# Will this change to a Trainium2 kernel pass its check?

The kernel runs 3 model parts in a row (ditl, santa, persimmon) on the 8 cores of one Trainium2 chip. It is written with Tile and Bass and kept as a source tree under src/, which a build step joins into one file. The check builds it, runs it in the instruction-level simulator with the race detector on, and compares the outputs with a reference. The source before the change passes.

## The change

~~~diff
--- a/src/common/consts.py
+++ b/src/common/consts.py
@@ -16,14 +16,14 @@
     ("square_db", (P, 8, 48), BF16, "d.out.b", "d.out.b", 156128),
     ("centred_dc", (P, 8, 32), F32, "d.out.b", "d.out.c", 180608),
     ("square_dc", (P, 8, 32), BF16, "d.out.b", "d.out.c", 203360),
-    ("centred_ea", (P, 8, 48), F32, "d.fin.a", "d.down.b", 120320),
-    ("square_ea", (P, 8, 48), BF16, "d.fin.a", "d.down.b", 121856),
-    ("centred_eb", (P, 8, 48), F32, "d.fin.b", "d.fin.b", 150144),
-    ("square_eb", (P, 8, 48), BF16, "d.fin.b", "d.fin.b", 72448),
-    ("centred_sa", (P, 16, 48), F32, "s.attn.a", "s.out.b", 100864),
-    ("square_sa", (P, 16, 48), BF16, "s.attn.a", "s.out.b", 125440),
-    ("centred_sb", (P, 16, 48), F32, "s.attn.b", "s.out.b", 191840),
-    ("square_sb", (P, 16, 48), BF16, "s.attn.b", "s.out.b", 103936),
+    ("centred_ea", (P, 8, 48), F32, "d.fin.a", "d.down.b", 121344),
+    ("square_ea", (P, 8, 48), BF16, "d.fin.a", "d.down.b", 15872),
+    ("centred_eb", (P, 8, 48), F32, "d.fin.b", "d.fin.b", 202080),
+    ("square_eb", (P, 8, 48), BF16, "d.fin.b", "d.fin.b", 148256),
+    ("centred_sa", (P, 16, 48), F32, "s.attn.a", "s.out.b", 191840),
+    ("square_sa", (P, 16, 48), BF16, "s.attn.a", "s.out.b", 133120),
+    ("centred_sb", (P, 16, 48), F32, "s.attn.b", "s.out.b", 100864),
+    ("square_sb", (P, 16, 48), BF16, "s.attn.b", "s.out.b", 151168),
     ("centred_p", (P, 16, 48), F32, "p.qkv", "p.qkv", 117760),
     ("square_p", (P, 16, 48), BF16, "p.qkv", "p.qkv", 39168),
     ("mean_8", (P, P), BF16, "start", "d.fin.b", 139296),
--- a/src/ditl/plan.py
+++ b/src/ditl/plan.py
@@ -46,8 +46,8 @@
     ("d_y_a", (P, 8, 48), BF16, "d.fin.a", "s.up.a", 195168),
     ("d_xn_b", (P, 3, 1024), BF16, "start", "start", 35360),
     ("d_mixed_b", (48, 8, 128), BF16, "start", "d.out.b", 154080),
-    ("d_hid_b", (P, 4, 384), BF16, "d.down.a", "d.fin.a", 117248),
-    ("d_part_b", (P, 8, 8, 48), BF16, "d.down.a", "d.down.b", 25120),
+    ("d_hid_b", (P, 4, 384), BF16, "d.down.a", "d.fin.a", 191840),
+    ("d_part_b", (P, 8, 8, 48), BF16, "d.down.a", "d.down.b", 113152),
     ("d_parts_b", (P, 8, 8, 48), BF16, "d.out.b", "d.fin.b", 129824),
     ("d_y_b", (P, 8, 48), BF16, "d.fin.b", "s.up.a", 65536),
     ("d_xn_c", (P, 2, 1024), BF16, "start", "start", 43008),
@@ -58,10 +58,10 @@
     ("d_ht_c", (P, 8, 32), BF16, "d.out.b", "d.out.c", 76224),
     ("d_h_c", (P, 8, 8, 32), BF16, "d.out.b", "d.down.b", 149792),
     ("d_mixed_c", (32, 8, 128), BF16, "start", "d.out.c", 182176),
-    ("d_hid_c", (P, 4, 256), BF16, "d.down.a", "d.down.b", 192672),
-    ("d_part_c", (P, 8, 8, 32), BF16, "d.down.a", "d.fin.b", 113152),
-    ("d_parts_c", (P, 8, 8, 32), BF16, "d.out.b", "s.attn.a", 83904),
-    ("d_y_c", (P, 8, 32), BF16, "d.fin.b", "s.up.b", 149632),
+    ("d_hid_c", (P, 4, 256), BF16, "d.down.a", "d.down.b", 119296),
+    ("d_part_c", (P, 8, 8, 32), BF16, "d.down.a", "d.fin.b", 163488),
+    ("d_parts_c", (P, 8, 8, 32), BF16, "d.out.b", "s.attn.a", 25120),
+    ("d_y_c", (P, 8, 32), BF16, "d.fin.b", "s.up.b", 104960),
     ("d_yrows0", (48, 1024), BF16, "s.up.a", "s.up.b", 102912),
     ("d_yrows1", (48, 1024), BF16, "s.up.a", "s.up.a", 133120),
     ("d_every0", (P, 3, 1024), BF16, "s.out.b", "s.up.b", 137344),
@@ -70,6 +70,7 @@
     ("d_mrow0", (P, 3, 128), BF16, "start", "d.attn.b", 119296),
     ("d_mrow1", (P, 3, 128), BF16, "start", "d.attn.b", 120064),
     ("d_v_bias", (P, 128), BF16, "d.mod", "d.attn.a", 73728),
+    ("d_probe", (1, 1), BF16, "d.down.a", "d.down.a", 85472),
     ("d_mt_a", (P, 8, 48), BF16, "d.out.a", "d.out.b", 73728),
     ("d_mt_b", (P, 8, 48), BF16, "d.out.b", "d.out.b", 80384),
     ("d_mt_c", (P, 8, 32), BF16, "d.out.b", "d.out.c", 82432),
--- a/src/ditl/run.py
+++ b/src/ditl/run.py
@@ -11,6 +11,8 @@
 from src.ditl import modulation
 from src.ditl import out as d_out
 from src.ditl.config import GROUPS as D_GROUPS
+from src.persimmon import load as p_load
+from src.persimmon.config import EARLY
 from src.santa import fold
 from src.santa import load as s_load
 from src.traffic import GROUPS as EXCHANGES
@@ -71,7 +73,7 @@
     env.loom.later("d.attn", d_attend.attend(env, p.roles, pool, p.scratch["d"]))
 def attention(p, name):
     if name == "a":
-        s_load.weight(p.env, "w_up")
+        s_load.up_weight(p.env)
     p.env.loom.until("d.attn.a" if name == "a" else "d.attn")
 def output(p, name):
     env, loom, roles, columns = p.env, p.env.loom, p.roles, p.d_columns
@@ -96,6 +98,9 @@
         loom.until("d.out.c", "d.up.a")
 def plan_mlp(p):
     env, loom, wide = p.env, p.env.loom, p.roles["wide"]
+    probe = env.nc.gpsimd.tensor_copy(env.take("d_probe")[:], env["d_h_c"][:1, 0, 0, :1])
+    env.stream.wait_for(probe.ins.name)
+    p_load.keys(env, EARLY)
     for name in "bc":
         loom.later(f"d.up.{name}", d_mlp.up(env, wide, p.plain if name == "b" else p.line, p.d[name]), after=(f"d.h.{name}", 8))
         loom.later(f"d.down.{name}", d_mlp.down(env, wide, p.d[name]), after=(f"d.up.{name}", 0))
--- a/src/persimmon/attend.py
+++ b/src/persimmon/attend.py
@@ -2,20 +2,23 @@
 from src.common.env import ACT, ALU, BF16, F32
 from src.common.geometry import P
 from src.common.linear import cost
+from src.common.loom import ACT as ON_ACT
+from src.common.loom import DVE, PE
 from src.persimmon.config import BLOCKS, CHUNK, FRAME, SCALE, SEQS
 X = mybir.AxisListType.X
-def flip_keys(env, banks, c):
-    nc, rows, half = env.nc, env[f"p_keys{c}"], CHUNK // 2
-    cols = env.take(f"p_keys{c}")
-    halves = [banks.next([P, half, BLOCKS, P], BF16) for _ in range(2)]
-    for b in range(CHUNK):
-        for block in range(BLOCKS):
-            nc.tensor.transpose(halves[b // half][:, b % half, block, :], rows[:, b, block, :], env["ident"][:])
-    nc.vector.tensor_copy(cols[:, :half, :, :], halves[0][:])
-    nc.scalar.copy(cols[:, half:, :, :], halves[1][:])
-    env.loom.side("dve", 0.7)
-    env.loom.side("act", 1.0)
-    yield cost(CHUNK * BLOCKS, P)
+def flip_keys(env, banks, chunks):
+    nc, half, turn = env.nc, CHUNK // 2, 0
+    for c in chunks:
+        keys = env[f"p_keys{c}"]
+        for at in (slice(0, half), slice(half, CHUNK)):
+            yield PE(cost(half * BLOCKS, P))
+            ps = banks.next([P, half, BLOCKS, P], BF16)
+            for b in range(half):
+                for block in range(BLOCKS):
+                    nc.tensor.transpose(ps[:, b, block, :], keys[:, at.start + b, block, :], env["ident"][:])
+            yield (DVE(0.7), ON_ACT(1.0))[turn % 2]
+            (nc.scalar.copy if turn % 2 else nc.vector.tensor_copy)(keys[:, at, :, :], ps[:])
+            turn += 1
 def pairs_of_q(env, banks):
     nc, out, v_cols = env.nc, env["p_q_pairs"], env.take("p_v_cols")
     for block in range(BLOCKS):
--- a/src/persimmon/config.py
+++ b/src/persimmon/config.py
@@ -9,6 +9,8 @@
 SCALE = 0.125
 TURNED = 16
 CHUNK = 6
+EARLY = range(6)
+LATE = range(6, SEQS // CHUNK)
 COLUMNS = (("persimmon_g_a", 16), ("persimmon_b_a", 16), ("persimmon_b_o", 2))
 SHARDS = {
     "persimmon_w_q": 1, "persimmon_b_q": 0, "persimmon_w_k": 1, "persimmon_b_k": 0, "persimmon_w_v": 1, "persimmon_b_v": 0,
--- a/src/persimmon/plan.py
+++ b/src/persimmon/plan.py
@@ -4,14 +4,14 @@
 TABLE = (
     ("p_rows", (P, 128), BF16, "start", "start", 83712),
     ("p_cols", (P, 34), F32, "start", "p.attn", 204384),
-    ("p_keys0", (P, 6, 2, 128), BF16, "s.out.b", "p.attn", 195936),
-    ("p_keys1", (P, 6, 2, 128), BF16, "s.out.b", "p.attn", 73728),
-    ("p_keys2", (P, 6, 2, 128), BF16, "s.out.b", "p.attn", 182176),
-    ("p_keys3", (P, 6, 2, 128), BF16, "s.out.b", "p.attn", 185696),
-    ("p_keys4", (P, 6, 2, 128), BF16, "s.out.b", "p.attn", 188768),
-    ("p_keys5", (P, 6, 2, 128), BF16, "s.out.b", "p.attn", 154272),
-    ("p_keys6", (P, 6, 2, 128), BF16, "s.out.b", "p.attn", 85504),
-    ("p_keys7", (P, 6, 2, 128), BF16, "s.out.b", "p.attn", 200544),
+    ("p_keys0", (P, 6, 2, 128), BF16, "d.down.a", "p.attn", 73728),
+    ("p_keys1", (P, 6, 2, 128), BF16, "d.down.a", "p.attn", 85504),
+    ("p_keys2", (P, 6, 2, 128), BF16, "d.down.a", "p.attn", 182176),
+    ("p_keys3", (P, 6, 2, 128), BF16, "d.down.a", "p.attn", 185696),
+    ("p_keys4", (P, 6, 2, 128), BF16, "d.down.a", "p.attn", 188768),
+    ("p_keys5", (P, 6, 2, 128), BF16, "d.down.a", "p.attn", 154272),
+    ("p_keys6", (P, 6, 2, 128), BF16, "s.up.a", "p.attn", 195936),
+    ("p_keys7", (P, 6, 2, 128), BF16, "s.up.a", "p.attn", 200544),
     ("p_v_past", (P, 48, 4, 64), BF16, "p.qkv", "p.attn", 40704),
     ("p_w_qkv", (P, 16, 3, 256), BF16, "s.up.a", "p.qkv", 157344),
     ("p_w_o0", (P, 8, 256), BF16, "p.qkv", "s.down.2", 65280),
--- a/src/persimmon/run.py
+++ b/src/persimmon/run.py
@@ -20,6 +20,7 @@
 def attention(p):
     env, work, pool = p.env, p.roles["late"], p.pool
     env.fill(4)
+    env.loom.until("s.down.0")
     collect(p, last=True, write=True, hold=(0, 1, 2))
     env.loom.settle("dve")
     p_attend.pairs_of_q(env, work)
--- a/src/program.py
+++ b/src/program.py
@@ -14,12 +14,12 @@
         banks = {
             "s1": (0, 1, 2), "s2": (3, 4, 5), "work": (4, 5), "pv": (6,), "pv_last": (0, 6), "wide": (0, 1, 2), "chain": (7,),
             "late": (4, 6, 7), "warm": (5,), "values": (6, 7), "early": (5,), "write": (2,),
-            "spare": (3,), "four": (4,), "six": (6,), "q_a": (4, 5), "q_b": (5, 3), "parts": (0, 1, 4), "up_a": (3, 7), "up_b": (0, 1, 3), "scores_a": (0, 1, 4), "scores_b": (0, 4), "turned": (6, 2), "keys_b": (0,), "out_a": (3,), "five": (5,), "out_b": (6,),
+            "spare": (3,), "four": (4,), "six": (6,), "q_a": (4, 5), "q_b": (5, 3), "parts": (0, 1, 4), "up_a": (3, 5), "up_b": (0, 1, 3), "scores_a": (0, 1, 4), "scores_b": (0, 4), "turned": (6, 2), "keys_b": (0,), "out_a": (3,), "five": (5,), "flip": (7,), "out_b": (6,),
         }
         self.roles = {name: Banks(arena, firsts, name) for name, firsts in banks.items()}
         self.scratch = {
             "d": {"w": Slots(arena, ("d_w0", "d_w1", "d_w2")), "mrow": Slots(arena, ("d_mrow0", "d_mrow1"))},
-            "s": {tag: Slots(arena, [f"s_{tag}{i}" for i in range(n)]) for tag, n in (("wr", 6), ("wc", 2))},
+            "s": {tag: Slots(arena, [f"s_{tag}{i}" for i in range(n)]) for tag, n in (("wr", 5), ("wc", 2))},
         }
         self.d_columns, self.s_columns, self.p_columns = (
             Columns(table, f"{tag}_rows", f"{tag}_cols") for table, tag in ((D_COLUMNS, "d"), (S_COLUMNS, "s"), (P_COLUMNS, "p"))
--- a/src/santa/load.py
+++ b/src/santa/load.py
@@ -7,6 +7,8 @@
     env.stream.load(w, q, (w[:, :, 2, :], _by_k(env, "w_k")), (w[:, :, 3, :], _by_k(env, "w_v")))
 def output_weight(env):
     env.stream.columns(env.take("s_w_o"), _by_k(env, "w_o"))
-def weight(env, name):
-    env.stream.paced(env.take(f"s_{name}"), _by_k(env, name))
+def up_weight(env):
+    env.stream.paced(env.take("s_w_up"), _by_k(env, "w_up"))
+def down_weight(env):
+    env.stream.columns(env.take("s_w_down"), _by_k(env, "w_down"))
 
--- a/src/santa/out.py
+++ b/src/santa/out.py
@@ -12,7 +12,7 @@
     yield f"s.attn.{g.name}"
     mixed = env[f"s_mt_{g.name}"]
     for i in range(PARTS):
-        own = env.take(f"s_opart_{g.name}{i}")
+        own = env.take(f"s_opart{i}")
         for m in range(M):
             ps, at = banks.next([P, g.cols]), (i * M + m) * P
             for h in range(HEADS):
@@ -28,7 +28,7 @@
     yield (free, 0)
     x, rounded = env["s_xf"][:, :, g.mine], env.take(f"s_xr_{g.name}")
     for i in range(PARTS):
-        yield (f"s.part.{g.name}{i}", 7)
+        yield (f"s.part.{g.name}{i}", 8 if g.name == "a" else 10)
         yield PE(cost(8, M * g.own))
         ps, ks = add_blocks(env, banks, f"s_oparts_{g.name}{i}", M * g.own), slice(i * M, i * M + M)
         yield DVE(1.1)
--- a/src/santa/plan.py
+++ b/src/santa/plan.py
@@ -3,42 +3,40 @@
 from src.common.geometry import P
 TABLE = (
     ("s_w_in", (P, 16, 4, 128), BF16, "d.mod", "d.down.a", 96768),
-    ("s_w_one", (P, 8, 4, 128), BF16, "d.out.c", "s.attn.a", 6144),
+    ("s_w_one", (P, 8, 4, 128), BF16, "d.out.c", "s.attn.a", 0),
     ("s_w_o", (P, 2, 2048), BF16, "d.mod", "s.attn.b", 16928),
     ("s_folding0", (P, 512), F32, "d.out.c", "d.down.a", 201312),
     ("s_folding1", (P, 512), F32, "d.out.c", "d.down.a", 80384),
-    ("s_q", (P, 2, 768), BF16, "d.fin.a", "s.out.a", 73728),
-    ("s_h1_a", (P, 8, 8, 48), BF16, "d.out.b", "s.attn.a", 0),
-    ("s_h1_b", (P, 8, 8, 48), BF16, "d.out.b", "s.attn.a", 156896),
-    ("s_opart_a0", (P, 8, 8, 48), BF16, "d.fin.b", "s.attn.b", 25120),
-    ("s_opart_a1", (P, 8, 8, 48), BF16, "d.fin.b", "s.attn.b", 195936),
-    ("s_opart_b0", (P, 8, 8, 48), BF16, "s.out.a", "s.out.b", 175328),
-    ("s_opart_b1", (P, 8, 8, 48), BF16, "s.out.a", "s.out.b", 0),
-    ("s_oparts_a0", (P, 8, 8, 48), BF16, "d.fin.b", "s.attn.b", 117760),
-    ("s_oparts_a1", (P, 8, 8, 48), BF16, "d.fin.b", "s.attn.b", 66304),
-    ("s_oparts_b0", (P, 8, 8, 48), BF16, "s.attn.a", "s.out.b", 169184),
-    ("s_oparts_b1", (P, 8, 8, 48), BF16, "s.attn.a", "s.out.b", 163040),
+    ("s_q", (P, 2, 768), BF16, "d.fin.a", "s.out.a", 29216),
+    ("s_h1_a", (P, 8, 8, 48), BF16, "d.out.b", "s.attn.a", 157344),
+    ("s_h1_b", (P, 8, 8, 48), BF16, "d.out.b", "s.attn.a", 8192),
+    ("s_opart0", (P, 8, 8, 48), BF16, "s.attn.a", "s.out.b", 66304),
+    ("s_opart1", (P, 8, 8, 48), BF16, "s.attn.a", "s.out.b", 175776),
+    ("s_oparts_a0", (P, 8, 8, 48), BF16, "d.fin.b", "s.attn.b", 195936),
+    ("s_oparts_a1", (P, 8, 8, 48), BF16, "d.fin.b", "s.attn.b", 117760),
+    ("s_oparts_b0", (P, 8, 8, 48), BF16, "s.attn.a", "s.out.b", 163488),
+    ("s_oparts_b1", (P, 8, 8, 48), BF16, "s.attn.a", "s.out.b", 169632),
     ("s_rows", (P, 128), BF16, "start", "start", 203360),
     ("s_cols", (P, 108), F32, "start", "s.up.b", 203872),
-    ("s_vec_bf", (P, 16), BF16, "d.mod", "d.out.c", 204352),
-    ("s_bias", (P, 4), F32, "d.out.b", "s.attn.a", 204320),
+    ("s_vec_bf", (P, 16), BF16, "d.mod", "d.out.c", 76736),
+    ("s_bias", (P, 4), F32, "d.out.b", "s.attn.a", 85440),
     ("s_w_up", (P, 16, 1024), BF16, "d.attn.a", "s.up.b", 32768),
     ("s_w_down", (P, 8, 2048), BF16, "s.up.a", "p.out", 0),
     ("s_k", (P, 768), BF16, "d.fin.a", "s.out.a", 137504),
     ("s_xf", (P, 16, 96), F32, "d.fin.a", "s.down.2", 77312),
     ("s_y", (P, 16, 96), BF16, "s.down.5", "s.down.2", 111104),
-    ("s_kv_own_a", (48, 2, 128), BF16, "d.fin.a", "d.fin.b", 88000),
-    ("s_kv_in_a", (P, 3, 2, 128), BF16, "d.out.b", "s.out.a", 191136),
-    ("s_n1_a", (P, 8, 48), BF16, "d.fin.a", "d.fin.b", 129056),
-    ("s_xr_a", (P, 16, 48), BF16, "s.attn.a", "s.out.b", 133120),
-    ("s_ht_a", (P, 16, 48), BF16, "s.attn.a", "s.up.a", 150144),
+    ("s_kv_own_a", (48, 2, 128), BF16, "d.fin.a", "d.fin.b", 129056),
+    ("s_kv_in_a", (P, 3, 2, 128), BF16, "d.out.b", "s.out.a", 83904),
+    ("s_n1_a", (P, 8, 48), BF16, "d.fin.a", "d.fin.b", 96768),
+    ("s_xr_a", (P, 16, 48), BF16, "s.attn.a", "s.out.b", 149632),
+    ("s_ht_a", (P, 16, 48), BF16, "s.attn.a", "s.up.a", 125440),
     ("s_h_a", (P, 8, 16, 48), BF16, "s.attn.a", "s.up.a", 88576),
     ("s_hid_a", (P, 8, 384), BF16, "s.out.a", "p.out", 126976),
     ("s_yrows0", (48, 2048), BF16, "p.attn", "s.down.2", 121344),
-    ("s_kv_own_b", (48, 2, 128), BF16, "d.fin.b", "s.out.a", 194208),
+    ("s_kv_own_b", (48, 2, 128), BF16, "d.fin.b", "s.out.a", 15872),
     ("s_kv_in_b", (P, 3, 2, 128), BF16, "d.out.b", "s.out.a", 14336),
-    ("s_n1_b", (P, 8, 48), BF16, "d.fin.b", "s.out.a", 15872),
-    ("s_xr_b", (P, 16, 48), BF16, "s.attn.b", "s.out.b", 151680),
+    ("s_n1_b", (P, 8, 48), BF16, "d.fin.b", "s.out.a", 103936),
+    ("s_xr_b", (P, 16, 48), BF16, "s.attn.b", "s.out.b", 134656),
     ("s_ht_b", (P, 16, 48), BF16, "s.attn.b", "s.up.b", 83712),
     ("s_h_b", (P, 8, 16, 48), BF16, "s.attn.a", "s.up.b", 105472),
     ("s_hid_b", (P, 8, 384), BF16, "s.up.b", "p.qkv", 88576),
@@ -47,9 +45,9 @@
     ("s_yrows3", (16, 2048), BF16, "s.down.2", "end", 8192),
     ("s_part_0", (P, 8, 16, 16), BF16, "s.down.5", "p.out", 107008),
     ("s_part_1", (P, 8, 16, 16), BF16, "s.down.5", "s.down.2", 102912),
-    ("s_kv_bias", (P, 2, 128), BF16, "d.fin.a", "d.fin.b", 156288),
-    ("s_mt_a", (P, 2, 8, 48), BF16, "d.fin.b", "s.out.a", 145184),
-    ("s_mt_b", (P, 2, 8, 48), BF16, "s.attn.a", "s.attn.b", 123904),
+    ("s_kv_bias", (P, 2, 128), BF16, "d.fin.a", "d.fin.b", 97536),
+    ("s_mt_a", (P, 2, 8, 48), BF16, "d.fin.b", "s.out.a", 143648),
+    ("s_mt_b", (P, 2, 8, 48), BF16, "s.attn.a", "s.attn.b", 202080),
     ("s_parts_0", (P, 8, 16, 16), BF16, "p.qkv", "p.attn", 94720),
     ("s_parts_1", (P, 8, 16, 16), BF16, "p.attn", "s.down.2", 133120),
     ("s_parts_2a", (P, 8, 8, 16), BF16, "p.attn", "s.down.2", 92672),
@@ -62,14 +60,13 @@
     ("s_every_1", (P, 1, 2048), BF16, "p.attn", "end", 165536),
     ("s_every_2", (P, 1, 2048), BF16, "p.attn", "end", 98816),
     ("s_probe", (1, 1), BF16, "s.up.a", "s.up.a", 73696),
-    ("s_wr0", (P, 768), BF16, "d.fin.b", "s.out.a", 103936),
-    ("s_wr1", (P, 768), BF16, "d.fin.b", "s.out.a", 192672),
-    ("s_wr2", (P, 768), BF16, "d.fin.b", "s.out.a", 153216),
-    ("s_wr3", (P, 768), BF16, "d.fin.b", "s.out.a", 146720),
-    ("s_wr4", (P, 768), BF16, "d.fin.b", "s.out.a", 151680),
-    ("s_wr5", (P, 768), BF16, "d.fin.b", "s.out.a", 202080),
-    ("s_wc0", (P, 768), BF16, "d.fin.b", "s.out.a", 143648),
-    ("s_wc1", (P, 768), BF16, "d.fin.b", "s.out.a", 154752),
+    ("s_wr0", (P, 768), BF16, "d.fin.b", "s.out.a", 146720),
+    ("s_wr1", (P, 768), BF16, "d.fin.b", "s.out.a", 100864),
+    ("s_wr2", (P, 768), BF16, "d.fin.b", "s.out.a", 151168),
+    ("s_wr3", (P, 768), BF16, "d.fin.b", "s.out.a", 145184),
+    ("s_wr4", (P, 768), BF16, "d.fin.b", "s.out.a", 102400),
+    ("s_wc0", (P, 768), BF16, "d.fin.b", "s.out.a", 123904),
+    ("s_wc1", (P, 768), BF16, "d.fin.b", "s.out.a", 152704),
 )
 def regions():
     return [Region(*row) for row in TABLE]
--- a/src/santa/project.py
+++ b/src/santa/project.py
@@ -48,5 +48,6 @@
         nc.scalar.activation(token_order(out, n), in_token_order(ps[:], n), ACT.Identity, bias=bias, scale=SCALE)
         env.loom.side("act", 0.5)
     weight, act = lambda k, m: env["s_w_one"][:, k, m, :], lambda k: env[f"s_h1_{g.name}"][:, :, k, :]
+    yield PE(0.0)
     yield from features_by_tokens(env, banks, weight, HALF, range(HEADS), act, g.cols, evacuate)
 
--- a/src/santa/run.py
+++ b/src/santa/run.py
@@ -1,13 +1,11 @@
-from itertools import chain
 from src.common.env import EXP_AND_LN
-from src.common.loom import braid
 from src.ditl import mlp as d_mlp
 from src.ditl.config import GROUPS as D_GROUPS
 from src.persimmon import attend as p_attend
 from src.persimmon import load as p_load
 from src.persimmon import out as p_out
 from src.persimmon import rows as p_rows
-from src.persimmon.config import CHUNK, SEQS
+from src.persimmon.config import EARLY, LATE
 from src.santa import attend as s_attend
 from src.santa import project
 from src.santa import load as s_load
@@ -43,11 +41,11 @@
     loom.chain("d.fin.b", _enter(p, "b"), after=("d.down.b", 9))
     loom.busy += 1
     _attend(p, "a", "turned", ())
+    loom.chain("p.flips", p_attend.flip_keys(env, roles["flip"], EARLY), after=("d.fin.a", 0), eager=False, low=True)
     loom.until("d.fin.b")
 def attention(p, name):
     env, loom, roles = p.env, p.env.loom, p.roles
     if name == "a":
-        p.flips = chain.from_iterable(p_attend.flip_keys(env, roles["work"], c) for c in range(SEQS // CHUNK))
         loom.chain("d.fin.c", d_mlp.finish(env, roles["five"], p.pool, p.d["c"]), after=("s.q.b", 0), eager=False, low=True)
         _attend(p, "b", "keys_b", (*s_attend.marks(p.s["a"]), "s.part.a1", "d.fin.c"))
         loom.chain("s.out.a", s_out.chain(env, roles["out_a"], p.pool, p.s_columns, p.s["a"], "s.q.b"), eager=3.0)
@@ -58,18 +56,17 @@
         loom.until("s.part.b1", "s.out.a")
         loom.chain("s.out.b", s_out.chain(env, roles["out_b"], p.pool, p.s_columns, p.s["b"], "s.out.a"), eager=3.0)
 def output(p, name):
-    if name == "b":
-        p_load.keys(p.env, range(SEQS // CHUNK))
     p.env.loom.until("s.attn.b" if name == "a" else "s.out.b")
 def up(p, name):
     env, loom, banks = p.env, p.env.loom, p.roles["write"]
     if name == "a":
         probe = env.nc.gpsimd.tensor_copy(env.take("s_probe")[:], env["s_h_b"][:1, 0, 0, :1])
         env.stream.wait_for(probe.ins.name)
-        s_load.weight(env, "w_down")
+        s_load.down_weight(env)
+        p_load.keys(env, LATE)
         p_load.weights(env)
         p_load.tables(env)
-        loom.later("s.up.b", braid(s_mlp.up(env, p.roles["up_b"], p.line, p.s["b"], p.s_columns.at["santa_b_up"][0]), p.flips), after=("s.up", 0))
+        loom.later("s.up.b", s_mlp.up(env, p.roles["up_b"], p.line, p.s["b"], p.s_columns.at["santa_b_up"][0]), after=("s.up", 0))
         env.fill(1)
         for i in range(2):
             d_mlp.write(env, banks, D_GROUPS[i], i)
@@ -77,9 +74,11 @@
         loom.until("s.up.a")
         return
     loom.mark("s.up")
+    loom.until("p.flips")
+    loom.chain("p.late", p_attend.flip_keys(env, p.roles["flip"], LATE), after=("s.up", 12), eager=False, low=True)
     loom.space(12)
     d_mlp.write(env, banks, D_GROUPS[2], 2)
-    loom.until("s.up.b")
+    loom.until("s.up.b", "p.late")
 def first_down(p):
     env, loom, wide, work = p.env, p.env.loom, p.roles["wide"], p.roles["late"]
     env.take("s_y")
~~~

## Review

The diff moves many tiles in four tables (consts.py and three plan tables), shortens the s_wr slots to five, raises the s.part waits to 8 and 10, and turns flip_keys into a chain on role flip. The question for this listing is where take, next, Slots, until, later, chain, wait_for, paced and columns are defined, so that the rules behind each hunk can be read.

~~~text
$ grep -rnE 'def (take|next|until|later|chain|space|side|settle|mark|wait_for|paced|columns|load|fill|add_blocks|keys|braid|features_by_tokens|cost|__getitem__|place|enter|phase|up_weight)\b|^class |"(flip|up_a|chain|write|five)"|d_probe|s_probe' src
src/ditl/first.py:22:def columns(env, banks, pool):
src/ditl/run.py:37:    p.columns_of_x, p.own_x = d_first.columns(env, wide, pool), d_first.own_columns(env, (p.roles["pv"], p.roles["chain"]))
src/ditl/run.py:80:        modulation.bias_through(env, roles["chain"], env["d_bias"][:, 3:7], lambda k, m: w_up[:, k, m * P : (m + 1) * P], 4, 3, up_bias)()
src/ditl/run.py:85:        chain_of("a", "chain", up_bias)
src/ditl/out.py:9:def chain(env, banks, pool, columns, g, bias=None):
src/common/pace.py:11:class Pace:
src/common/pace.py:59:    def take(self, stage, us, start):
src/common/line.py:3:class Line:
src/common/line.py:22:class Plain:
src/common/arena.py:8:class Region:
src/common/arena.py:29:class Arena:
src/common/arena.py:37:    def enter(self, stage):
src/common/arena.py:45:    def take(self, name):
src/common/arena.py:51:class Banks:
src/common/arena.py:54:    def next(self, shape, dtype=mybir.dt.float32):
src/common/arena.py:58:class Slots:
src/common/arena.py:61:    def next(self, shape=None, dtype=None):
src/common/loom.py:7:class Step:
src/common/loom.py:11:class Wait:
src/common/loom.py:14:class At:
src/common/loom.py:18:class Task:
src/common/loom.py:26:class Loom:
src/common/loom.py:31:    def later(self, scope, work, after=(), low=False):
src/common/loom.py:33:    def chain(self, scope, work, after=(), eager=True, low=False):
src/common/loom.py:42:    def mark(self, name):
src/common/loom.py:48:    def side(self, engine, us, start=None):
src/common/loom.py:107:    def until(self, *marks):
src/common/loom.py:112:    def space(self, us):
src/common/loom.py:117:    def fill(self, us):
src/common/loom.py:122:    def settle(self, engine, us=0.0):
src/common/loom.py:131:def braid(main, side, every=1):
src/common/geometry.py:6:class Group:
src/common/stream.py:6:class Stream:
src/common/stream.py:11:    def wait_for(self, name):
src/common/stream.py:13:    def load(self, tile, *parts, engine=None):
src/common/stream.py:18:    def paced(self, tile, source):
src/common/stream.py:38:    def columns(self, tile, source, width=512, cuts=None):
src/common/consts.py:40:def load(env):
src/common/columns.py:3:class Columns:
src/common/columns.py:11:    def load(self, env, engine=None):
(68 lines in all)
~~~

The listing put Region, Arena, Banks and Slots in src/common/arena.py at lines 8 to 61, and src/santa/plan.py feeds the rows of its table to Region. The question here is how take and a bank place a tile, and what happens when two live regions overlap.

~~~text
$ cat -n src/common/arena.py | sed -n '1,70p'
1	from dataclasses import dataclass
2	from concourse import bass, mybir
3	SBUF_BYTES = 200 * 1024
4	BANK_BYTES = 2048
5	BANKS = 8
6	ALIGN = 32
7	@dataclass(frozen=True)
8	class Region:
9	    name: str
10	    shape: tuple
11	    dtype: object
12	    first: str
13	    last: str
14	    at: int
15	    @property
16	    def bytes(self):
17	        n = mybir.dt.size(self.dtype)
18	        for extent in self.shape[1:]:
19	            n *= extent
20	        return -(-n // ALIGN) * ALIGN
21	def check_plan(regions, stages):
22	    when, placed = {s: i for i, s in enumerate(stages)}, []
23	    for r in regions:
24	        lo, hi, end = when[r.first], when[r.last], r.at + r.bytes
25	        assert lo <= hi and end <= SBUF_BYTES, r
26	        for other, a, b, x, y in placed:
27	            assert other != r.name and not (a < end and r.at < b and x <= hi and lo <= y), f"{r.name} meets {other}"
28	        placed.append((r.name, r.at, end, lo, hi))
29	class Arena:
30	    def __init__(self, tc, stack, regions, stages):
31	        self.regions = {r.name: r for r in regions}
32	        check_plan(regions, stages)
33	        self.when, self.now = {s: i for i, s in enumerate(stages)}, 0
34	        self.strays = set()
35	        self.sbuf = stack.enter_context(tc.tile_pool(name="arena", bufs=1))
36	        self.psum = stack.enter_context(tc.tile_pool(name="banks", bufs=1, space=bass.MemoryType.PSUM))
37	    def enter(self, stage):
38	        assert self.when[stage] >= self.now, f"{stage} comes too late"
39	        self.now = self.when[stage]
40	    def check(self, name):
41	        r = self.regions[name]
42	        if not self.when[r.first] <= self.now <= self.when[r.last]:
43	            stage = next(s for s, i in self.when.items() if i == self.now)
44	            self.strays.add(f"{name} lives {r.first}..{r.last}, used in {stage}")
45	    def take(self, name):
46	        self.check(name)
47	        r = self.regions[name]
48	        return self.sbuf.tile(list(r.shape), r.dtype, name=name, offset=r.at)
49	    def bank(self, first, shape, dtype, name):
50	        return self.psum.tile(shape, dtype, name=name, offset=first * BANK_BYTES)
51	class Banks:
52	    def __init__(self, arena, firsts, name):
53	        self.arena, self.firsts, self.name, self.turn = arena, firsts, name, 0
54	    def next(self, shape, dtype=mybir.dt.float32):
55	        first = self.firsts[self.turn % len(self.firsts)]
56	        self.turn += 1
57	        return self.arena.bank(first, shape, dtype, self.name)
58	class Slots:
59	    def __init__(self, arena, names):
60	        self.arena, self.names, self.turn = arena, names, 0
61	    def next(self, shape=None, dtype=None):
62	        r = self.arena.regions[self.names[self.turn % len(self.names)]]
63	        self.arena.check(r.name)
64	        self.turn += 1
65	        return self.arena.sbuf.tile(list(shape or r.shape), dtype or r.dtype, name=r.name, offset=r.at)
~~~

The first listing put until, space, side, chain and mark in src/common/loom.py, and the diff adds chains p.flips and p.late, PE(0.0) and a wait on s.up with second number 12. The question is what the second number in after means.

~~~text
$ cat -n src/common/loom.py | sed -n '1,80p'
1	from dataclasses import dataclass
2	WARM_FROM = 2.0
3	HOP = 0.06
4	SLACK = 0.35
5	EAGER = {"pe": 0.3, "dve": 0.8, "act": 0.8, "pool": 0.8}
6	@dataclass(frozen=True)
7	class Step:
8	    engine: str
9	    us: float
10	@dataclass(frozen=True)
11	class Wait:
12	    us: float
13	@dataclass(frozen=True)
14	class At:
15	    time: float
16	PE, DVE, ACT, POOL = (lambda us, engine=engine: Step(engine, us) for engine in ("pe", "dve", "act", "pool"))
17	@dataclass
18	class Task:
19	    scope: str
20	    work: object
21	    after: tuple
22	    chain: bool
23	    eager: bool | float = True
24	    ready: float = 0.0
25	    step: object = None
26	class Loom:
27	    def __init__(self, nc, warm):
28	        self.nc, self.warm, self.tasks, self.reached = nc, warm, [], {}
29	        self.t = dict.fromkeys(("pe", "dve", "act", "pool"), 0.0)
30	        self.busy = 0
31	    def later(self, scope, work, after=(), low=False):
32	        self._add(Task(scope, work, after, False), low)
33	    def chain(self, scope, work, after=(), eager=True, low=False):
34	        self._add(Task(scope, work, after, True, eager), low)
35	    def _add(self, task, low=False):
36	        task.ready, task.low = self.t["pe"], low
37	        rank = lambda e: (e.low, not e.chain)
38	        at = sum(rank(e) <= rank(task) for e in self.tasks)
39	        self.tasks.insert(at, task)
40	        if task.chain:
41	            self._resume(task)
42	    def mark(self, name):
43	        self.reached[name] = max(self.reached.get(name, 0.0), self.t["pe"])
44	    def due(self, mark, us):
45	        return mark in self.reached and self.t["pe"] >= self.reached[mark] + us
46	    def spend(self, us):
47	        self.t["pe"] += us
48	    def side(self, engine, us, start=None):
49	        self.t[engine] = max(self.t[engine], (self.t["pe"] if start is None else start) + HOP) + us
50	    def _start(self, task):
51	        mark, us = task.after or (None, 0)
52	        if mark is not None and mark not in self.reached:
53	            return None
54	        slack = SLACK if task.step and task.step.engine == "pe" else 0.0
55	        ready = max(task.ready + slack, self.reached[mark] + us if mark else 0.0)
56	        return max(self.t[task.step.engine if task.step else "pe"], ready)
57	    def _resume(self, task):
58	        while True:
59	            with self.nc.named_scope(task.scope):
60	                item = next(task.work, None)
61	            if item is None:
62	                self.tasks.remove(task)
63	                self.reached[task.scope] = max(task.ready, self.t["pe"]) if not task.chain else task.ready
64	                return
65	            if isinstance(item, Wait):
66	                task.ready += item.us
67	            elif isinstance(item, str):
68	                self.reached[item] = task.ready if task.chain else self.t["pe"]
69	            elif isinstance(item, (tuple, At)):
70	                if isinstance(item, At):
71	                    task.ready = item.time
72	                else:
73	                    task.after = item
74	                task.step = None
75	                return
76	            else:
77	                break
78	        task.step = item if isinstance(item, Step) else None
79	        if task.step is None:
80	            self.t["pe"] += item
~~~

Arena.take and Banks.next place a tile at a fixed offset (arena.py 45-57), check_plan refuses two regions that overlap in both bytes and stages (line 27), and the loom's second number in after is a time added to a mark (lines 52-55). Those lines did not show until, space and fill, which the diff uses around p.flips and s.up.a; what do these emit while a chain holds a bank?

~~~text
$ cat -n src/common/loom.py | sed -n '80,150p'
80	            self.t["pe"] += item
81	            task.ready = self.t["pe"]
82	    def _pick(self, force=False):
83	        best = None
84	        for task in self.tasks:
85	            start = self._start(task)
86	            if start is None:
87	                continue
88	            lead = EAGER[task.step.engine] if task.eager is True and task.step else float(task.eager)
89	            key = start - (lead if task.chain and task.step else 0.0)
90	            if best is None or key < best[0] - 1e-9:
91	                best = (key, start, task)
92	        if best:
93	            return best[1:]
94	        assert not force or self.tasks
95	        return (self.t["pe"], self.tasks[0]) if force else None
96	    def _advance(self, start, task):
97	        task.after = ()
98	        engine = task.step.engine if task.step else "pe"
99	        idle = start - self.t["pe"]
100	        if engine == "pe" and idle > WARM_FROM and not self.busy:
101	            self.warm(idle - WARM_FROM / 2)
102	        self.t[engine] = start
103	        if task.step:
104	            self.t[engine] = start + task.step.us
105	            task.ready = start + task.step.us + HOP
106	        self._resume(task)
107	    def until(self, *marks):
108	        for mark in marks:
109	            while mark not in self.reached:
110	                assert self.tasks, f"nothing reaches {mark}"
111	                self._advance(*self._pick(force=True))
112	    def space(self, us):
113	        end = self.t["pe"] + us
114	        while self.t["pe"] < end and (found := self._pick()) and found[0] < end:
115	            self._advance(*found)
116	        return end - self.t["pe"]
117	    def fill(self, us):
118	        us = self.space(us)
119	        if us > WARM_FROM and not self.busy:
120	            self.warm(us - WARM_FROM / 2)
121	        self.t["pe"] += max(0.0, us)
122	    def settle(self, engine, us=0.0):
123	        self.side(engine, us)
124	        self.fill(max(0.0, self.t[engine] + HOP - self.t["pe"]))
125	    def follow(self, scope, work):
126	        self.chain(scope, work)
127	        self.until(scope)
128	    def wait(self, mark, us):
129	        self.until(mark)
130	        self.fill(self.reached[mark] + us - self.t["pe"])
131	def braid(main, side, every=1):
132	    for i, item in enumerate(main):
133	        yield item
134	        if i % every == every - 1:
135	            extra = next(side, None)
136	            if extra is not None:
137	                yield extra
138	    yield from side
~~~

until, space and fill advance tasks in a time order, and lines 101 and 120 of loom.py can issue warm between two steps of a chain when the idle time passes 2.0 and busy is not set. Role up_a moves from bank 7 to bank 5, and program.py gives warm bank 5 too. Where is warm defined, who raises and lowers busy, and which callers use roles up_a, values, late, write and chain?

~~~text
$ grep -rnE 'warm|busy|up_a"|"flip"|"values"|"late"|"chain"|"write"|"early"|"five"|"q_a"|"q_b"|"parts"' src
src/ditl/run.py:37:    p.columns_of_x, p.own_x = d_first.columns(env, wide, pool), d_first.own_columns(env, (p.roles["pv"], p.roles["chain"]))
src/ditl/run.py:80:        modulation.bias_through(env, roles["chain"], env["d_bias"][:, 3:7], lambda k, m: w_up[:, k, m * P : (m + 1) * P], 4, 3, up_bias)()
src/ditl/run.py:85:        chain_of("a", "chain", up_bias)
src/ditl/attend.py:59:    q_b = queries_or_keys(env, roles["early"], GROUPS[1], 0, False)
src/ditl/attend.py:60:    fillers = [(("shift", 0), q_b, ()), (("third", 0), values(env, roles["values"]), ())]
src/schedule.py:4:from src.common.warm import warmer
src/schedule.py:44:    env.loom = Loom(env.nc, warmer(env, program.roles["warm"]))
src/common/warm.py:3:def warmer(env, banks):
src/common/warm.py:4:    def warm(us):
src/common/warm.py:8:    return warm
src/common/loom.py:27:    def __init__(self, nc, warm):
src/common/loom.py:28:        self.nc, self.warm, self.tasks, self.reached = nc, warm, [], {}
src/common/loom.py:30:        self.busy = 0
src/common/loom.py:100:        if engine == "pe" and idle > WARM_FROM and not self.busy:
src/common/loom.py:101:            self.warm(idle - WARM_FROM / 2)
src/common/loom.py:119:        if us > WARM_FROM and not self.busy:
src/common/loom.py:120:            self.warm(us - WARM_FROM / 2)
src/common/attention.py:100:    env.loom.busy += 1
src/common/attention.py:130:    env.loom.busy -= 1
src/santa/run.py:18:    env, pool, s, banks = p.env, p.pool, p.s[name], p.roles["chain" if name == "a" else "spare"]
src/santa/run.py:33:    loom.chain(f"s.parts.{name}", s_out.parts(env, roles["parts"], s), eager=False)
src/santa/run.py:44:    loom.busy += 1
src/santa/run.py:51:        loom.chain("d.fin.c", d_mlp.finish(env, roles["five"], p.pool, p.d["c"]), after=("s.q.b", 0), eager=False, low=True)
src/santa/run.py:54:        loom.later("s.up.a", s_mlp.up(env, roles["up_a"], p.plain, p.s["a"], p.s_columns.at["santa_b_up"][0]), after=("s.h.a", 8))
src/santa/run.py:57:        loom.busy -= 1
src/santa/run.py:65:    env, loom, banks = p.env, p.env.loom, p.roles["write"]
src/santa/run.py:84:    env, loom, wide, work = p.env, p.env.loom, p.roles["wide"], p.roles["late"]
src/santa/run.py:94:    env, work = p.env, p.roles["late"]
src/santa/run.py:105:    p_out.project_out(p.env, p.roles["late"])
src/santa/run.py:106:    p.env.loom.warm(2)
src/persimmon/run.py:7:    env, work = p.env, p.roles["late"]
src/persimmon/run.py:21:    env, work, pool = p.env, p.roles["late"], p.pool
src/program.py:15:            "s1": (0, 1, 2), "s2": (3, 4, 5), "work": (4, 5), "pv": (6,), "pv_last": (0, 6), "wide": (0, 1, 2), "chain": (7,),
src/program.py:16:            "late": (4, 6, 7), "warm": (5,), "values": (6, 7), "early": (5,), "write": (2,),
src/program.py:17:            "spare": (3,), "four": (4,), "six": (6,), "q_a": (4, 5), "q_b": (5, 3), "parts": (0, 1, 4), "up_a": (3, 7), "up_b": (0, 1, 3), "scores_a": (0, 1, 4), "scores_b": (0, 4), "turned": (6, 2), "keys_b": (0,), "out_a": (3,), "five": (5,), "out_b": (6,),
~~~

warm is built in src/common/warm.py lines 3 to 8, busy falls at santa/run.py line 57, and up_a is used at line 54 there; these lines did not show how up is fed. Which steps stand between busy falling, fill(1), the writes and until s.up.a?

~~~text
$ cat -n src/santa/run.py | sed -n '14,93p'
14	from src.santa import mlp as s_mlp
15	from src.santa import out as s_out
16	from src.santa.config import DOWN_ORDER
17	def _enter(p, name):
18	    env, pool, s, banks = p.env, p.pool, p.s[name], p.roles["chain" if name == "a" else "spare"]
19	    yield from d_mlp.finish(env, banks, pool, p.d[name])
20	    yield from project.spread(env, banks, pool, s)
21	    yield f"s.h1.{name}"
22	    if name == "a":
23	        project.bias_diagonals(env)
24	    yield from project.keys_and_values(env, banks, s)
25	    yield f"s.kv.{name}"
26	    project.residual(env, p.s_columns, s)
27	def _attend(p, name, banks, before):
28	    env, loom, roles, s = p.env, p.env.loom, p.roles, p.s[name]
29	    env.take(f"s_mt_{name}")
30	    loom.chain(f"s.q.{name}", project.queries(env, roles[f"q_{name}"], s), after=("s.h1.a", 8) if name == "a" else ("s.part.a1", 0), eager=False)
31	    loom.chain(f"s.keys.{name}", project.place_keys(env, roles[banks], s, before), after=(f"s.kv.{name}", 7))
32	    s_attend.begin(env, loom, roles, p.scratch["s"], p.pool, s, (f"s.q.{name}", *before))
33	    loom.chain(f"s.parts.{name}", s_out.parts(env, roles["parts"], s), eager=False)
34	def enter(p, name):
35	    env, loom, roles = p.env, p.env.loom, p.roles
36	    if name == "a":
37	        for tile in ("s_k", "s_q", "s_xf"):
38	            env.take(tile)
39	        loom.chain("d.fin.a", _enter(p, "a"), after=("d.down.a", 10))
40	        loom.until("d.down.b")
41	        return
42	    env.nc.scalar.preload_act_table_set(EXP_AND_LN)
43	    loom.chain("d.fin.b", _enter(p, "b"), after=("d.down.b", 9))
44	    loom.busy += 1
45	    _attend(p, "a", "turned", ())
46	    loom.until("d.fin.b")
47	def attention(p, name):
48	    env, loom, roles = p.env, p.env.loom, p.roles
49	    if name == "a":
50	        p.flips = chain.from_iterable(p_attend.flip_keys(env, roles["work"], c) for c in range(SEQS // CHUNK))
51	        loom.chain("d.fin.c", d_mlp.finish(env, roles["five"], p.pool, p.d["c"]), after=("s.q.b", 0), eager=False, low=True)
52	        _attend(p, "b", "keys_b", (*s_attend.marks(p.s["a"]), "s.part.a1", "d.fin.c"))
53	        loom.chain("s.out.a", s_out.chain(env, roles["out_a"], p.pool, p.s_columns, p.s["a"], "s.q.b"), eager=3.0)
54	        loom.later("s.up.a", s_mlp.up(env, roles["up_a"], p.plain, p.s["a"], p.s_columns.at["santa_b_up"][0]), after=("s.h.a", 8))
55	        loom.until("s.attn.a", "s.q.b", "d.fin.c")
56	    else:
57	        loom.busy -= 1
58	        loom.until("s.part.b1", "s.out.a")
59	        loom.chain("s.out.b", s_out.chain(env, roles["out_b"], p.pool, p.s_columns, p.s["b"], "s.out.a"), eager=3.0)
60	def output(p, name):
61	    if name == "b":
62	        p_load.keys(p.env, range(SEQS // CHUNK))
63	    p.env.loom.until("s.attn.b" if name == "a" else "s.out.b")
64	def up(p, name):
65	    env, loom, banks = p.env, p.env.loom, p.roles["write"]
66	    if name == "a":
67	        probe = env.nc.gpsimd.tensor_copy(env.take("s_probe")[:], env["s_h_b"][:1, 0, 0, :1])
68	        env.stream.wait_for(probe.ins.name)
69	        s_load.weight(env, "w_down")
70	        p_load.weights(env)
71	        p_load.tables(env)
72	        loom.later("s.up.b", braid(s_mlp.up(env, p.roles["up_b"], p.line, p.s["b"], p.s_columns.at["santa_b_up"][0]), p.flips), after=("s.up", 0))
73	        env.fill(1)
74	        for i in range(2):
75	            d_mlp.write(env, banks, D_GROUPS[i], i)
76	            loom.space(5)
77	        loom.until("s.up.a")
78	        return
79	    loom.mark("s.up")
80	    loom.space(12)
81	    d_mlp.write(env, banks, D_GROUPS[2], 2)
82	    loom.until("s.up.b")
83	def first_down(p):
84	    env, loom, wide, work = p.env, p.env.loom, p.roles["wide"], p.roles["late"]
85	    env.take("s_y")
86	    env.nc.scalar.preload_act_table_set(EXP_AND_LN)
87	    for j in DOWN_ORDER:
88	        loom.later(f"s.down.{j}", s_mlp.down(env, wide, j))
89	    loom.wait("s.down.5", 7)
90	    s_mlp.finish(env, work, p.unfinished.pop(0))
91	    p_rows.gather_x(env)
92	    env.fill(6.5)
93	def collect(p, last=False, write=False, hold=()):
~~~

Line 57 lowers busy before line 58, so warm is allowed while s.up.a of line 54 may be in flight, and s.out.b at line 59 carries a lead of 3.0, which can be picked ahead and leave an idle of more than 2.0. project.py's hunk names features_by_tokens, and persimmon imports cost from src.common.linear. Does features_by_tokens hold a bank open over a yield in src/common/linear.py?

~~~text
$ cat -n src/common/linear.py | sed -n '1,45p'
1	from src.common import exchange
2	from src.common.geometry import CORES, P
3	COLUMN = 1 / 1950
4	LEAST = 0.026
5	GRAIN = 0.5
6	def cost(matmuls, columns):
7	    return matmuls * max(LEAST, columns * COLUMN + 0.002)
8	def accumulate(env, ps, pairs):
9	    for _ in accumulating(env, ps, len(pairs), lambda i: pairs[i], 0):
10	        pass
11	def accumulating(env, ps, n, pair, columns, arrivals=None):
12	    traced = 0.0
13	    for i in range(n):
14	        lhsT, rhs = pair(i)
15	        product = env.nc.tensor.matmul(ps, lhsT=lhsT, rhs=rhs, start=i == 0, stop=i == n - 1)
16	        if arrivals:
17	            exchange.read(env, arrivals, product)
18	        traced += cost(1, columns)
19	        if traced >= GRAIN and i < n - 1:
20	            yield traced
21	            traced = 0.0
22	    yield traced
23	def features_by_tokens(env, banks, weight, k_tiles, m_tiles, act, cols, evacuate):
24	    for m in m_tiles:
25	        ps = banks.next([P, cols])
26	        yield from accumulating(env, ps[:], k_tiles, lambda k: (weight(k, m), act(k)), cols)
27	        evacuate(m, ps)
28	def few_tokens(env, banks, weight, k_tiles, m_tiles, act, n, arrivals=None):
29	    ps = banks.next([P, m_tiles, n])
30	    for m in range(m_tiles):
31	        for k in range(k_tiles):
32	            product = env.nc.tensor.matmul(ps[:, m, :], lhsT=weight(k, m), rhs=act(k), start=k == 0, stop=k == k_tiles - 1)
33	            if arrivals:
34	                exchange.read(env, arrivals, product)
35	    return ps
36	def add_blocks(env, banks, name, n):
37	    ps, recv = banks.next([P, n]), env[name][:].rearrange("p r k t -> p r (k t)")
38	    for r in range(CORES):
39	        product = env.nc.tensor.matmul(ps[:], lhsT=env["ident"][:], rhs=recv[:, r, :], start=r == 0, stop=r == CORES - 1)
40	        exchange.read(env, name, product)
41	    return ps
~~~

accumulating yields after about 0.5 of traced time (lines 19-20), so features_by_tokens keeps its PSUM tile of line 25 open until evacuate at line 27. If warm issues in between, bank 5 is decisive. What does warm in src/common/warm.py put on its bank: a new tile taken on each call, or a tile kept from the start?

~~~text
$ cat -n src/common/warm.py | sed -n '1,12p'
1	from src.common.geometry import P
2	EACH = 0.068
3	def warmer(env, banks):
4	    def warm(us):
5	        ps = banks.next([P, P])
6	        for _ in range(max(1, int(us / EACH))):
7	            env.nc.tensor.matmul(ps[:], lhsT=env["ident"][:], rhs=env["ident"][:], start=True, stop=True)
8	    return warm
~~~

warm takes a new tile on bank 5 at each call (warm.py line 5), so a call between two yields of s.up.a on bank 5 puts a fresh tile over an open one. The out hunk shows a chain of PE and DVE steps with waits of 8 and 10, run as s.out.b with lead 3.0. Which steps does this chain yield?

~~~text
$ cat -n src/santa/out.py | sed -n '1,75p'
1	from src.common import exchange
2	from src.common.geometry import P
3	from src.common.linear import add_blocks, cost
4	from src.common.loom import DVE, PE
5	from src.common.norm import column_norm
6	from src.santa.attend import marks
7	from src.santa.config import EPS, HEADS, K, PARTS
8	M = K // PARTS
9	def parts(env, banks, g):
10	    for mark in marks(g):
11	        yield (mark, 0)
12	    yield f"s.attn.{g.name}"
13	    mixed = env[f"s_mt_{g.name}"]
14	    for i in range(PARTS):
15	        own = env.take(f"s_opart_{g.name}{i}")
16	        for m in range(M):
17	            ps, at = banks.next([P, g.cols]), (i * M + m) * P
18	            for h in range(HEADS):
19	                rhs = mixed[:, h, :, :].rearrange("p r t -> p (r t)")
20	                env.nc.tensor.matmul(ps[:], lhsT=env["s_w_o"][:, h, at : at + P], rhs=rhs, start=h == 0, stop=h == HEADS - 1)
21	            copy = env.nc.scalar.copy if m % 2 else env.nc.vector.tensor_copy
22	            copy(own[:, :, m, :], ps[:].rearrange("p (r t) -> p r t", t=g.own))
23	            env.loom.side("act" if m % 2 else "dve", 0.15 + g.cols / 1000)
24	            yield cost(HEADS, g.cols)
25	        exchange.scatter_columns(env, f"s_oparts_{g.name}{i}", own[:])
26	        yield f"s.part.{g.name}{i}"
27	def chain(env, banks, pool, columns, g, free):
28	    yield (free, 0)
29	    x, rounded = env["s_xf"][:, :, g.mine], env.take(f"s_xr_{g.name}")
30	    for i in range(PARTS):
31	        yield (f"s.part.{g.name}{i}", 7)
32	        yield PE(cost(8, M * g.own))
33	        ps, ks = add_blocks(env, banks, f"s_oparts_{g.name}{i}", M * g.own), slice(i * M, i * M + M)
34	        yield DVE(1.1)
35	        total, out = ps[:].rearrange("p (k t) -> p k t", k=M), x[:, ks, :]
36	        env.nc.vector.tensor_add(rounded[:, ks, :], total, out)
37	        env.nc.vector.tensor_add(out, total, out)
38	    own = env.take(f"s_ht_{g.name}")
39	    yield from column_norm(env, banks, pool, f"s{g.name}", own[:], x, rounded[:], K, g.own, EPS, g.name == "a", columns.of(env, "santa_g_m"), columns.of(env, "santa_b_m"))
40	    exchange.gather_columns(env, f"s_h_{g.name}", own[:])
41	    yield f"s.h.{g.name}"
42	    env.nc.gpsimd.tensor_add(x, x, columns.of(env, "santa_b_down").unsqueeze(2).to_broadcast([P, K, g.own]))
~~~

out.py lines 32-39 showed a PE step, a DVE step of 1.1 and then column_norm, imported from src.common.norm at line 5; idle between them depends on the steps inside. This grep asks which steps column_norm yields, so that an idle above 2.0 at a PE step can be worked out, and where Plain and Line are defined.

~~~text
$ grep -rnE 'yield .*(DVE|ACT|POOL|PE|Wait|At)\(|yield from (column_norm|features_by|stat|_)|def (column_norm|up|finish|gelu|_stat|stat)|class (Plain|Line)|Plain\(|line = |banks\.next.*cols' src/common
src/common/norm.py:26:def column_norm(env, banks, pool, tag, out, x, rounded, k_tiles, n, eps, by_table, gain=None, bias=None):
src/common/norm.py:28:    yield PE(0.045 * k_tiles)
src/common/norm.py:30:    yield DVE(work)
src/common/norm.py:33:    yield ACT(0.9 * work)
src/common/norm.py:38:    yield PE(0.045 * k_tiles)
src/common/norm.py:40:    yield DVE(0.2)
src/common/norm.py:44:        yield ACT(0.55)
src/common/norm.py:47:        yield DVE(2.0)
src/common/norm.py:49:    yield DVE(work)
src/common/norm.py:52:        yield DVE(work)
src/common/line.py:3:class Line:
src/common/line.py:22:class Plain:
src/common/linear.py:25:        ps = banks.next([P, cols])
src/common/attention.py:63:        ps = banks.next([P, cols])
src/common/attention.py:116:            yield At(start)
src/common/attention.py:141:        yield ON_PE(0.3)
src/common/rowwise.py:24:    yield PE(cost(1, u.keys + P))
src/common/rowwise.py:30:    yield DVE(0.12 + u.keys / 960)
src/common/rowwise.py:34:    yield ON_ACT(0.2 + u.keys / 1300)
src/common/rowwise.py:38:    yield DVE(0.2 + u.keys / 1900)
src/common/rowwise.py:43:    yield PE(cost(n, P))
src/common/rowwise.py:49:    yield ON_ACT(0.15 + u.keys / 1300)
src/common/rowwise.py:52:    yield PE(cost(n, P))
src/common/rowwise.py:55:    yield DVE(0.25)
~~~

norm.py lines 28 to 40 give PE, DVE(work), ACT(0.9 * work) and a second PE step; the grep did not show the value of work nor Plain's body. The second PE step idles by the DVE and ACT times plus hops and a slack of 0.35, so work decides whether 2.0 is passed. What is work for 16 tiles of 48, and which engine steps does column_norm put between its two PE steps?

~~~text
$ cat -n src/common/norm.py | sed -n '20,56p'
20	    nc.scalar.activation(out[:, 0:1], minus[:], ACTIVATION.Copy, scale=-root)
21	def _feature_mean(env, banks, x, k_tiles, n):
22	    ps = banks.next([P, n])
23	    for k in range(k_tiles):
24	        env.nc.tensor.matmul(ps[:], lhsT=env[f"mean_{k_tiles}"][:], rhs=x[:, k, :], start=k == 0, stop=k == k_tiles - 1)
25	    return ps
26	def column_norm(env, banks, pool, tag, out, x, rounded, k_tiles, n, eps, by_table, gain=None, bias=None):
27	    nc, shape, work = env.nc, [P, k_tiles, n], 0.1 + k_tiles * n / 900
28	    yield PE(0.045 * k_tiles)
29	    mean = _feature_mean(env, banks, rounded, k_tiles, n)
30	    yield DVE(work)
31	    centred, square = (env.take(f"{name}_{tag}")[:] for name in ("centred", "square"))
32	    nc.vector.tensor_sub(centred, x, mean[:].unsqueeze(1).to_broadcast(shape))
33	    yield ACT(0.9 * work)
34	    nc.scalar.activation(square, centred, ACTIVATION.Square)
35	    if gain is not None:
36	        env.loom.side("dve", work)
37	        nc.vector.tensor_mul(centred, centred, gain.unsqueeze(2).to_broadcast(shape))
38	    yield PE(0.045 * k_tiles)
39	    var = _feature_mean(env, banks, square, k_tiles, n)
40	    yield DVE(0.2)
41	    spread, rstd = pool.tile([P, n], F32, name=f"cn_spread_{tag[-1]}"), pool.tile([P, n], F32, name=f"cn_rstd_{tag[-1]}")
42	    nc.vector.tensor_scalar(spread[:], var[:], float(eps), None, ALU.add)
43	    if by_table:
44	        yield ACT(0.55)
45	        rsqrt.by_table(env, rstd[:], spread[:])
46	    else:
47	        yield DVE(2.0)
48	        rsqrt.by_newton(env, pool, rstd[:], spread[:], [P, n])
49	    yield DVE(work)
50	    nc.vector.tensor_mul(out if bias is None else centred, centred, rstd[:].unsqueeze(1).to_broadcast(shape))
51	    if bias is not None:
52	        yield DVE(work)
53	        nc.vector.tensor_add(out, centred, bias.unsqueeze(2).to_broadcast(shape))
~~~

norm.py line 27 gives work 0.1 + 16 * 48 / 900 = 0.953, so the second PE step (line 38) starts 0.06 + 0.953 + 0.06 + 0.858 + 0.06 + 0.35 = 2.341 after the first ends if DVE and ACT are free, above 2.0 and inside lead 3.0; the ACT step lies between. Does santa's up really go through linear.py, and where does Plain read the bank?

~~~text
$ grep -rnE 'features_by_tokens\(|def up\(|Plain|[Gg]elu|accumulating\(|def .*\bps\b|lambda m, ps|line\.|self\.env\.nc|evacuate\(|WARM_FROM' src
src/ditl/mlp.py:9:def up(env, banks, line, g):
src/ditl/mlp.py:14:        def evacuate():
src/ditl/mlp.py:15:            return env.nc.scalar.activation(hid()[:, m, :], ps[:], ACT.Gelu_apprx_tanh, bias=bias[:, 3 + m : 4 + m])
src/ditl/mlp.py:17:        yield from line.product(ps, K, pair, g.cols, [w(), h()], [hid(), bias], "scalar", evacuate, f"d_h_{g.name}")
src/ditl/mlp.py:21:    def evacuate(m, ps):
src/ditl/mlp.py:25:    yield from features_by_tokens(env, banks, weight, M, range(K), act, g.cols, evacuate)
src/ditl/attend.py:23:    def evacuate(_, ps):
src/ditl/attend.py:30:    return features_by_tokens(env, banks, lambda k, m: env["d_w_qkv"][:, k, m, :], K, (m,), lambda k: env["d_h1"][:, k, cols], g.cols, evacuate)
src/ditl/modulation.py:59:def add_gated(env, out, x, ps, n, s, rounded=None):
src/common/line.py:8:    def product(self, ps, n, pair, columns, reads, writes, engine, evacuate, arrivals=None):
src/common/line.py:19:            evacuate().then_inc(emptied, 1)
src/common/line.py:22:class Plain:
src/common/line.py:25:    def product(self, ps, n, pair, columns, reads, writes, engine, evacuate, arrivals=None):
src/common/line.py:26:        yield from accumulating(self.env, ps[:], n, pair, columns, arrivals)
src/common/line.py:27:        evacuate()
src/common/loom.py:2:WARM_FROM = 2.0
src/common/loom.py:100:        if engine == "pe" and idle > WARM_FROM and not self.busy:
src/common/loom.py:101:            self.warm(idle - WARM_FROM / 2)
src/common/loom.py:119:        if us > WARM_FROM and not self.busy:
src/common/loom.py:120:            self.warm(us - WARM_FROM / 2)
src/common/stream.py:17:                (engine or self.env.nc.sync).dma_start(out=out, in_=source).then_inc(sem, 16)
src/common/stream.py:20:        queue, cuts = self.env.nc.sync, [slice(k, k + step) for k in range(0, tile.shape[1], step)]
src/common/linear.py:8:def accumulate(env, ps, pairs):
src/common/linear.py:9:    for _ in accumulating(env, ps, len(pairs), lambda i: pairs[i], 0):
src/common/linear.py:11:def accumulating(env, ps, n, pair, columns, arrivals=None):
src/common/linear.py:23:def features_by_tokens(env, banks, weight, k_tiles, m_tiles, act, cols, evacuate):
src/common/linear.py:26:        yield from accumulating(env, ps[:], k_tiles, lambda k: (weight(k, m), act(k)), cols)
src/common/linear.py:27:        evacuate(m, ps)
src/common/attention.py:153:        def add(ps, lo, cols, stop):
src/santa/mlp.py:9:def up(env, banks, line, g, first):
src/santa/mlp.py:14:        def evacuate():
src/santa/mlp.py:16:            return env.nc.scalar.activation(out, in_token_order(ps[:], n), ACT.Gelu_apprx_tanh, bias=bias[:, first + m : first + m + 1])
src/santa/mlp.py:18:        yield from line.product(ps, K, pair, g.cols, [w(), h()], [hid(), bias], "scalar", evacuate, f"s_h_{g.name}")
src/santa/mlp.py:27:            yield from accumulating(env, ps[:, i, :], M, pair, P)
src/santa/project.py:46:    def evacuate(m, ps):
src/santa/project.py:51:    yield from features_by_tokens(env, banks, weight, HALF, range(HEADS), act, g.cols, evacuate)
src/santa/run.py:64:def up(p, name):
src/build.py:112:            self.edit(n.lineno, line.index(n.name.encode(), line.index(b"class " if isinstance(n, ast.ClassDef) else b"def ", n.col_offset) + 4), n.name, self.prefix + n.name)
src/program.py:3:from src.common.line import Line, Plain
src/program.py:27:        self.line, self.plain = Line(env, "line"), Plain(env)
~~~

santa/mlp.py line 18 runs through line.product, not features_by_tokens, and line.py lines 26-27 of Plain evacuate after all yields of accumulating, so the bank stays open. That grep showed no tile-library rule and no allocation line of up. Does the check report a deadlock from warm's tile on bank 5?

## Verdict

1. The change gives up_a banks (3, 5) instead of (3, 7); flip now has bank 7, as chain, late and values do. program.py line 16 gives warm bank 5.
2. santa/run.py line 54 runs s.up.a with p.plain. line.py lines 26-27 evacuate only after accumulating, which yields at every 0.5 of traced time (linear.py lines 19-20). A PSUM tile stays open across yields.
3. Line 57 lowers busy; line 59 chains s.out.b with lead 3.0, likely while s.up.a is unfinished. In column_norm, work is 0.1 + 16 * 48 / 900 = 0.953. The second PE step (norm.py line 38) starts 0.06 + 0.953 + 0.06 + 0.858 + 0.06 + 0.35 = 2.341 after the first ends if DVE and ACT are free; this passes WARM_FROM 2.0 and lies inside the lead, so loom.py line 101 likely calls warm.
4. warm.py line 5 takes a new tile on bank 5. Before, banks 3 and 7 kept it apart from s.up.a. Now, if s.up.a's open tile is the one on bank 5, warm's matmul likely waits for that tile's release, while its remaining matmuls stand behind on PE and its evacuation, on the scalar engine, needs them: deadlock. Which bank is open then was not worked out, and the tile library's rule was not read.
5. Open, weighed lower: overlaps and lifetimes of moved regions (arena.py line 27 would refuse them), strays, reuse of s_opart0 and s_opart1 by both groups, early key loads behind d_probe, five s_wr slots, and bank 7 shared by flip, chain and late.

Forecast: deadlock.

## The check

~~~text
tile_stack_ditl_santa_persimmon.py: 46 modules, 2281 lines
E   concourse.bass_interp.DeadlockException: Deadlock detected!
E   Tile warm_3523 (needed by I-3524, InstMatmult from src/common/warm.py:7) is waiting for a slot of tag 'offset=10240 bytes=2048 bufs=1 align_bytes=32' of pool 'banks' (bufs=1); all of that tag's slots are held by up_a_3471.
E   If the tiles on a line above must be live at the same time, raise bufs= for their tag or give some of them another tag.
E   If tiles on the same bytes must be live at the same time, give one of them other bytes, for example with offset= or a larger ring window.
Core 0 deadlocked waiting for tile slot warm_3523 (space=PSUM, bytes=262144, tag=Some("offset=10240 bytes=2048 bufs=1 align_bytes=32_banks_98")) in I-3524
(cores stuck: [0]; every core's waits and its program are in check.log)
1 failed
~~~

## Finding the cause

The output shows warm_3523 at offset 10240, which is 5 * 2048, waiting for up_a_3471, so up_a and warm collide on bank 5. A replacement bank apart from warm's is sought. Which calls use each role in src/program.py, so that the users of banks 0, 1 and 4 beside up_a are known?

~~~text
$ grep -rnE 'roles\[|roles\.|\broles\b.*\(|"(pv_last|scores_[ab]|keys_b|four|six|s1|s2|work|wide|turned|out_[ab]|spare)"' src
src/ditl/run.py:20:    env, work = p.env, p.roles["work"]
src/ditl/run.py:36:    env, work, wide, pool = p.env, p.roles["work"], p.roles["wide"], p.pool
src/ditl/run.py:39:    p.columns_of_x, p.own_x = d_first.columns(env, wide, pool), d_first.own_columns(env, (p.roles["pv"], p.roles["chain"]))
src/ditl/run.py:53:    env, work, wide, pool, columns = p.env, p.roles["work"], p.roles["wide"], p.pool, p.d_columns
src/ditl/run.py:82:        modulation.bias_through(env, roles["chain"], env["d_bias"][:, 3:7], lambda k, m: w_up[:, k, m * P : (m + 1) * P], 4, 3, up_bias)()
src/ditl/run.py:84:        work = d_out.chain(env, roles[banks], p.pool, columns, p.d[name], bias)
src/ditl/run.py:89:        loom.later("fold.bias", fold.input_bias(env, roles["spare"], p.s_columns))
src/ditl/run.py:90:        loom.later("d.up.a", d_mlp.up(env, roles["wide"], p.plain, p.d["a"]), after=("d.h.a", 8))
src/ditl/run.py:91:        chain_of("b", "four")
src/ditl/run.py:93:        chain_of("c", "six")
src/ditl/run.py:96:        loom.later("d.down.a", d_mlp.down(env, roles["wide"], p.d["a"]), after=("d.up.a", 0))
src/ditl/run.py:100:    env, loom, wide = p.env, p.env.loom, p.roles["wide"]
src/ditl/attend.py:55:    shift, units = attention.row_shift(env, roles["s2"]), []
src/ditl/attend.py:58:        units += [_unit(env, roles, scratch, g, h, rows, shift) for h in range(HEADS)]
src/ditl/attend.py:59:    q_b = queries_or_keys(env, roles["early"], GROUPS[1], 0, False)
src/ditl/attend.py:60:    fillers = [(("shift", 0), q_b, ()), (("third", 0), values(env, roles["values"]), ())]
src/schedule.py:44:    env.loom = Loom(env.nc, warmer(env, program.roles["warm"]))
src/common/attention.py:94:        "first": lambda u: maxima(env, cfg, roles["s1"], pool, units[units.index(u) :][:side_by_side]),
src/common/attention.py:96:        "third": lambda u: blend(env, cfg, roles["pv_last" if u in units[-side_by_side:] else "pv"], pool, u.w, u),
src/common/attention.py:97:        "second": lambda u: weights(env, cfg, roles["s2"], u.w, u),
src/common/rowwise.py:25:    scores = roles["scores"].next([P, u.keys])
src/common/rowwise.py:44:    bank = roles["turned"].next([P, BANK])
src/santa/run.py:16:    env, pool, s, banks = p.env, p.pool, p.s[name], p.roles["chain" if name == "a" else "spare"]
src/santa/run.py:28:    loom.chain(f"s.q.{name}", project.queries(env, roles[f"q_{name}"], s), after=("s.h1.a", 8) if name == "a" else ("s.part.a1", 0), eager=False)
src/santa/run.py:29:    loom.chain(f"s.keys.{name}", project.place_keys(env, roles[banks], s, before), after=(f"s.kv.{name}", 7))
src/santa/run.py:30:    s_attend.begin(env, loom, roles, p.scratch["s"], p.pool, s, (f"s.q.{name}", *before))
src/santa/run.py:31:    loom.chain(f"s.parts.{name}", s_out.parts(env, roles["parts"], s), eager=False)
src/santa/run.py:43:    _attend(p, "a", "turned", ())
src/santa/run.py:44:    loom.chain("p.flips", p_attend.flip_keys(env, roles["flip"], EARLY), after=("d.fin.a", 0), eager=False, low=True)
src/santa/run.py:49:        loom.chain("d.fin.c", d_mlp.finish(env, roles["five"], p.pool, p.d["c"]), after=("s.q.b", 0), eager=False, low=True)
src/santa/run.py:50:        _attend(p, "b", "keys_b", (*s_attend.marks(p.s["a"]), "s.part.a1", "d.fin.c"))
src/santa/run.py:51:        loom.chain("s.out.a", s_out.chain(env, roles["out_a"], p.pool, p.s_columns, p.s["a"], "s.q.b"), eager=3.0)
src/santa/run.py:52:        loom.later("s.up.a", s_mlp.up(env, roles["up_a"], p.plain, p.s["a"], p.s_columns.at["santa_b_up"][0]), after=("s.h.a", 8))
src/santa/run.py:57:        loom.chain("s.out.b", s_out.chain(env, roles["out_b"], p.pool, p.s_columns, p.s["b"], "s.out.a"), eager=3.0)
src/santa/run.py:61:    env, loom, banks = p.env, p.env.loom, p.roles["write"]
src/santa/run.py:69:        loom.later("s.up.b", s_mlp.up(env, p.roles["up_b"], p.line, p.s["b"], p.s_columns.at["santa_b_up"][0]), after=("s.up", 0))
src/santa/run.py:78:    loom.chain("p.late", p_attend.flip_keys(env, p.roles["flip"], LATE), after=("s.up", 12), eager=False, low=True)
src/santa/run.py:83:    env, loom, wide, work = p.env, p.env.loom, p.roles["wide"], p.roles["late"]
src/santa/run.py:93:    env, work = p.env, p.roles["late"]
src/santa/run.py:104:    p_out.project_out(p.env, p.roles["late"])
(46 lines in all)
~~~

Users of banks 0, 1 and 4 during santa include q_a (4, 5), parts (0, 1, 4), keys_b (0,), up_b (0, 1, 3), wide (0, 1, 2) and late (4, 6, 7), from run.py lines 28 to 104, and the scores roles (rowwise.py line 25). Whether s.up.a can overlap parts of group b is open. Where does santa's up take s_hid_a and its bank, given that s_hid_a lives from s.out.a on?

~~~text
$ cat -n src/santa/mlp.py | sed -n '1,30p'
1	from src.common import exchange
2	from src.common.env import ACT
3	from src.common.flip import columns_to_rows
4	from src.common.geometry import CORES, OWN, P, in_token_order, token_order
5	from src.common.linear import accumulating, add_blocks
6	from src.santa.config import DOWN_ORDER, GROUPS, K, M
7	def _part(j):
8	    return f"s_part_{DOWN_ORDER.index(j) % 2}"
9	def up(env, banks, line, g, first):
10	    env.take(f"s_hid_{g.name}")
11	    hid, h, w, n = lambda: env[f"s_hid_{g.name}"], lambda: env[f"s_h_{g.name}"], lambda: env["s_w_up"], len(g.tiles)
12	    for m in range(M):
13	        ps, bias = banks.next([P, g.cols]), env["s_cols"]
14	        def evacuate():
15	            out = token_order(hid()[:, m, :], n)
16	            return env.nc.scalar.activation(out, in_token_order(ps[:], n), ACT.Gelu_apprx_tanh, bias=bias[:, first + m : first + m + 1])
17	        pair = lambda k: (w()[:, k, m * P : (m + 1) * P], h()[:, :, k, :])
18	        yield from line.product(ps, K, pair, g.cols, [w(), h()], [hid(), bias], "scalar", evacuate, f"s_h_{g.name}")
19	def down(env, banks, j):
20	    g, at = GROUPS[j // 3], (j % 3) * P
21	    env.take(_part(j))
22	    for m in range(0, K, 4):
23	        ps = banks.next([P, 4, P])
24	        for i in range(4):
25	            col = (m + i) * P
26	            pair = lambda k: (env["s_w_down"][:, k, col : col + P], env[f"s_hid_{g.name}"][:, k, at : at + P])
27	            yield from accumulating(env, ps[:, i, :], M, pair, P)
28	        out = env[_part(j)][:, :, m : m + 4, :].rearrange("p r m i -> p m r i")
29	        copy = env.nc.scalar.copy if m % 8 else env.nc.vector.tensor_copy
30	        copy(out, ps[:].rearrange("p m (r i) -> p m r i", r=CORES))
~~~

A separate question is whether a use outside a region's stages is refused: who reads strays?

~~~text
$ grep -rnE 'strays|STAGES|stages|\.enter\(|"s\.attn"|"attention"' src
src/main.py:19:        arena = Arena(tc, stack, schedule.regions(), schedule.STAGES)
src/schedule.py:14:STAGES = (
src/schedule.py:29:    yield "d.fin.a", lambda: santa.enter(p, "a")
src/schedule.py:31:    yield "d.fin.b", lambda: santa.enter(p, "b")
src/schedule.py:47:            env.arena.enter(stage)
src/schedule.py:51:    assert not env.arena.strays, "\n".join(sorted(env.arena.strays))
src/common/pace.py:5:STAGES = ("shift", "second", "first", "third")
src/common/pace.py:38:        starts = {s: at for s in STAGES if (at := self.ready(s)) is not None}
src/common/arena.py:21:def check_plan(regions, stages):
src/common/arena.py:22:    when, placed = {s: i for i, s in enumerate(stages)}, []
src/common/arena.py:30:    def __init__(self, tc, stack, regions, stages):
src/common/arena.py:32:        check_plan(regions, stages)
src/common/arena.py:33:        self.when, self.now = {s: i for i, s in enumerate(stages)}, 0
src/common/arena.py:34:        self.strays = set()
src/common/arena.py:44:            self.strays.add(f"{name} lives {r.first}..{r.last}, used in {stage}")
src/common/attention.py:93:    stages = {
src/common/attention.py:119:            streams[stage] = stages[stage](units[u])
~~~

The source alone does not show which tiles lay on the banks around the stall. Which lines of check.log name up_a or warm?

~~~text
$ grep -rnE 'up_a_|warm_3|parts_3|scores_b_3|out_b_3|flip_3' check.log
28500:Core 0 deadlocked waiting for tile slot warm_3523 (space=PSUM, bytes=262144, tag=Some("offset=10240 bytes=2048 bufs=1 align_bytes=32_banks_98")) in instruction I-3524
32550:E   Tile warm_3523 (needed by I-3524, InstMatmult from src/common/warm.py:7) is waiting for a slot of tag 'offset=10240 bytes=2048 bufs=1 align_bytes=32' of pool 'banks' (bufs=1); all of that tag's slots are held by up_a_3471.
~~~

santa/mlp.py lines 10-13 take s_hid_a and then a bank. s_hid_a lives from s.out.a, and schedule.py line 51 refuses strays; whether s.up.a starts before santa/run.py (line 58 before the change) has waited for s.part.b1 stays open. Does the kernel pass once up_a leaves bank 5 for bank 4?

The message names warm_3523, needed by I-3524 from warm.py line 7, waiting for the slot at offset 10240, which is 5 * 2048, held by up_a_3471. The change set up_a in src/program.py to (3, 5), while warm has bank 5. s.up.a keeps its tile open over the yields of accumulating (line.py lines 26-27). During those yields s.out.b, with lead 3.0, is likely advanced to a PE step with an idle above 2.0, so that loom.py line 101 issues warm on bank 5. The warm matmul waits for the slot held by up_a_3471, whose remaining matmuls likely stand behind it on PE. Bank 7 now serves flip, so up_a goes to bank 4. Parts, q_a, the scores roles and late have bank 4 too; whether their tiles meet those of s.up.a was not worked out.

~~~diff
--- a/src/program.py
+++ b/src/program.py
@@ -14,7 +14,7 @@
         banks = {
             "s1": (0, 1, 2), "s2": (3, 4, 5), "work": (4, 5), "pv": (6,), "pv_last": (0, 6), "wide": (0, 1, 2), "chain": (7,),
             "late": (4, 6, 7), "warm": (5,), "values": (6, 7), "early": (5,), "write": (2,),
-            "spare": (3,), "four": (4,), "six": (6,), "q_a": (4, 5), "q_b": (5, 3), "parts": (0, 1, 4), "up_a": (3, 5), "up_b": (0, 1, 3), "scores_a": (0, 1, 4), "scores_b": (0, 4), "turned": (6, 2), "keys_b": (0,), "out_a": (3,), "five": (5,), "flip": (7,), "out_b": (6,),
+            "spare": (3,), "four": (4,), "six": (6,), "q_a": (4, 5), "q_b": (5, 3), "parts": (0, 1, 4), "up_a": (3, 4), "up_b": (0, 1, 3), "scores_a": (0, 1, 4), "scores_b": (0, 4), "turned": (6, 2), "keys_b": (0,), "out_a": (3,), "five": (5,), "flip": (7,), "out_b": (6,),
         }
         self.roles = {name: Banks(arena, firsts, name) for name, firsts in banks.items()}
         self.scratch = {
~~~

The build likely gets past the wait of warm for up_a, since banks 3 and 4 have no warm tile, and the kernel likely passes. The moved regions and the early key loads were not checked line by line, so another failure there stays possible.

~~~text
tile_stack_ditl_santa_persimmon.py: 46 modules, 2281 lines
Relative error of output 0 in the simulator: 2.257e-03
Relative error of output 1 in the simulator: 4.634e-03
Relative error of output 2 in the simulator: 5.182e-03
1 passed
~~~

## Why

In src/program.py the change moved role up_a from banks (3, 7) to (3, 5), while warm has bank 5. Under Plain in src/common/line.py, a PSUM tile of s.up.a is evacuated after the last yield of accumulating, so other work can be issued while it is open. The build stopped because warm_3523, at offset 10240 (5 * 2048) and needed by the matmul of src/common/warm.py line 7, waited for the slot held by up_a_3471; matmuls still owed to that tile likely stood behind it on PE. The patch changed only up_a, to (3, 4), and the check passed, which bears out the conflict on bank 5. The runs do not isolate which call issued warm.

The source before the change, with up_a on (3, 7), and the patched version, on (3, 4), kept up_a off warm's bank 5 and passed; with (3, 5) the build deadlocked.

Read before the verdict: src/common/arena.py:1-70, src/common/loom.py:1-80, src/common/loom.py:80-150, src/santa/run.py:14-93, src/common/linear.py:1-45, src/common/warm.py:1-12, src/santa/out.py:1-75, src/common/norm.py:20-56.
